# Will this change to a Trainium2 kernel pass its check?

The kernel runs 3 model parts in a row (qformer, siglip, santa) on the 8 cores of one Trainium2 chip. It is written with Tile and Bass and kept as a source tree under src/, which a build step joins into one file. The check builds it, runs it in the instruction-level simulator with the race detector on, and compares the outputs with a reference. The source before the change passes.

## The change

~~~diff
--- a/src/common/arena.py
+++ b/src/common/arena.py
@@ -22,10 +22,11 @@
             self.at[name] = (offset, size)
             offset += size
         self.size = offset
+        self.ping = nc.alloc_sbuf_tensor_at("ping", [16, 8, 16], BF16, offset=self.base + offset)
         self.banks = [nc.alloc_psum_tensor(f"bank{i}", [128, 512], F32) for i in range(8)]
     @staticmethod
     def total():
-        return sum(ZONES.values())
+        return sum(ZONES.values()) + 256
     def place(self, name, zone, at, shape, dtype=BF16):
         start, size = self.at[zone]
         need = mybir.dt.size(dtype)
--- a/src/common/exchange.py
+++ b/src/common/exchange.py
@@ -7,6 +7,11 @@
     def __init__(self, kit, posts):
         self.kit, self.posts = kit, posts
         shared = [ap for aps in posts.values() for ap in aps]
+        tags = [k for k in posts if k in ("parts", "mix3", "parts3", "xn0")]
+        self.ping_to = kit.arena.ping
+        for tag in tags:
+            posts = {**posts, **{f"p{tag}{r}": [] for r in range(8)}}
+        shared = shared + [self.ping_to[:, :, :]]
         self.context = kit.tc.collective(replica_groups=GROUP, shared_outs=shared, sems=len(posts))
         self.cc = self.context.__enter__()
         self.slots = dict(zip(posts, self.cc.sems, strict=True))
@@ -15,6 +20,8 @@
         for kind, dst, src, pattern, sizes in sends:
             form = {kind: pattern, "sizes": sizes}
             total += self.cc.remote_dma_broadcast_einops(dst, src, remote_sem=self.slots[name], **form)
+        if name in ("parts", "mix3", "parts3", "xn0"):
+            self.ping("p" + name, self.ping_to, sends[0][2].tensor[0:16, 0:16] if name != "mix3" else sends[0][2].tensor[0:16, 0, 0:16])
         self.cc.wait_inc(self.slots[name], total, acquire=list(self.posts[name]))
     def swap(self, name, sends):
         for arm in self.kit.tc.SwitchCoreId([mybir.EngineType.Pool], n=NODE):
@@ -33,6 +40,14 @@
             arrivals = [(len(sends(o // 2)), self.route(o, rank)["dma_engine_mask"]) for o in range(rank % 2, CORES, 2)]
             total = sum(n * bin(mask).count("1") for n, mask in arrivals)
             self.cc.wait_inc(slot, total, acquire=list(self.posts[name]))
+    def ping(self, tag, dst, src):
+        for arm in self.kit.tc.SwitchCoreId([mybir.EngineType.Pool], n=NODE):
+            rank = arm.logical % CORES
+            self.cc.remote_dma(dst[:, rank, :], src, remote_sem=self.slots[f"{tag}{rank}"], **self.route(arm.logical, arm.logical - rank))
+            if rank == 0:
+                for r in range(CORES):
+                    n = bin(self.route(r, 0)["dma_engine_mask"]).count("1")
+                    self.cc.wait_inc(self.slots[f"{tag}{r}"], n, acquire=[dst[:, :, :]], block_collective=True)
     def to_first(self, name, sends):
         slot = self.slots[name]
         masks = {rank: self.route(rank, 0)["dma_engine_mask"] for rank in range(CORES)}
~~~

## Review

The change adds a ping tile above the zones and a ping send ahead of the wait in one method of src/common/exchange.py. What does that file do around the sends, the waits and the context?

~~~text
$ cat -n src/common/exchange.py | sed -n '1,80p'
1	from concourse import mybir
2	from concourse.libnrt import PhysicalAddress, get_dma_mask_from_physical, logical_to_physical_core_id
3	from src.common.mesh import CORES
4	GROUP = [list(range(CORES))]
5	NODE = 128
6	class Exchange:
7	    def __init__(self, kit, posts):
8	        self.kit, self.posts = kit, posts
9	        shared = [ap for aps in posts.values() for ap in aps]
10	        self.context = kit.tc.collective(replica_groups=GROUP, shared_outs=shared, sems=len(posts))
11	        self.cc = self.context.__enter__()
12	        self.slots = dict(zip(posts, self.cc.sems, strict=True))
13	    def post(self, name, sends):
14	        total = 0
15	        for kind, dst, src, pattern, sizes in sends:
16	            form = {kind: pattern, "sizes": sizes}
17	            total += self.cc.remote_dma_broadcast_einops(dst, src, remote_sem=self.slots[name], **form)
18	        self.cc.wait_inc(self.slots[name], total, acquire=list(self.posts[name]))
19	    def swap(self, name, sends):
20	        for arm in self.kit.tc.SwitchCoreId([mybir.EngineType.Pool], n=NODE):
21	            route = self.route(arm.logical, arm.logical ^ 1)
22	            for dst, src in sends:
23	                self.cc.remote_dma(dst, src, remote_sem=self.slots[name], **route)
24	            total = len(sends) * bin(route["dma_engine_mask"]).count("1")
25	        self.cc.wait_inc(self.slots[name], total, acquire=list(self.posts[name]))
26	    def to_half(self, name, sends):
27	        slot = self.slots[name]
28	        for arm in self.kit.tc.SwitchCoreId([mybir.EngineType.Pool], n=NODE):
29	            rank = arm.logical % CORES
30	            for other in range(rank % 2, CORES, 2):
31	                for dst, src in sends(rank // 2):
32	                    self.cc.remote_dma(dst, src, remote_sem=slot, **self.route(arm.logical, arm.logical - rank + other))
33	            arrivals = [(len(sends(o // 2)), self.route(o, rank)["dma_engine_mask"]) for o in range(rank % 2, CORES, 2)]
34	            total = sum(n * bin(mask).count("1") for n, mask in arrivals)
35	            self.cc.wait_inc(slot, total, acquire=list(self.posts[name]))
36	    def to_first(self, name, sends):
37	        slot = self.slots[name]
38	        masks = {rank: self.route(rank, 0)["dma_engine_mask"] for rank in range(CORES)}
39	        for arm in self.kit.tc.SwitchCoreId([mybir.EngineType.Pool], n=NODE):
40	            rank = arm.logical % CORES
41	            for dst, src in sends(rank):
42	                self.cc.remote_dma(dst, src, remote_sem=slot, **self.route(arm.logical, arm.logical - rank))
43	            if rank == 0:
44	                total = sum(len(sends(r)) * bin(masks[r]).count("1") for r in range(CORES))
45	                self.cc.wait_inc(slot, total, acquire=list(self.posts[name]))
46	    @staticmethod
47	    def route(here, there):
48	        source, target = logical_to_physical_core_id(here), logical_to_physical_core_id(there)
49	        address = PhysicalAddress.from_phys(target)
50	        mask = get_dma_mask_from_physical(source, target)
51	        return {"pid": address.pnc, "routing_id": address.rid, "dma_engine_mask": mask}
52	    def close(self):
53	        self.context.__exit__(None, None, None)
54	def gather(dst, src, pattern, **sizes):
55	    return "repeat", dst, src, pattern, sizes
56	def scatter(dst, src, pattern, **sizes):
57	    return "rearrange", dst, src, pattern, sizes
~~~

Lines 6 to 57 show one collective context per Exchange, one semaphore per post, and waits only on the named slot. Where is Exchange constructed and used, with which post names, tiles and sends?

~~~text
$ grep -rnE 'Exchange\(|\.post\(|\.swap\(|to_half\(|to_first\(|\.close\(|parts3|mix3|"xn0"|"parts"' src
src/schedule.py:33:        wires = Exchange(kit, one.posts())
src/schedule.py:42:        wires.close()
src/schedule.py:43:        wires = Exchange(kit, two.posts(one))
src/schedule.py:49:        wires.close()
src/schedule.py:50:        wires = Exchange(kit, three.posts(two))
src/schedule.py:57:        wires.close()
src/common/exchange.py:26:    def to_half(self, name, sends):
src/common/exchange.py:36:    def to_first(self, name, sends):
src/qformer/layer.py:38:    wires.post("mix1", [gather(plan.all1_a[:, :, :], plan.mix1_a[:, :], ROWS), gather(plan.all1_b[:, :, :], plan.mix1_b[:, :], ROWS)])
src/qformer/layer.py:48:    wires.swap("keys", source.key_swap(plan))
src/qformer/layer.py:76:    wires.swap("values", source.value_swap(plan))
src/qformer/layer.py:77:def to_half(plan):
src/qformer/layer.py:107:    wires.to_half("mix2", to_half(plan))
src/qformer/layer.py:138:    wires.post("parts", [scatter(plan.parts[:, :], plan.part[:, :], "R (S r) n -> S (R r) n")])
src/qformer/layer.py:153:    wires.post("xn0", [gather(plan.all_xn0[:, :, :], plan.xn0[:, :], "R (t r) n -> S (R r) t n", t=2)])
src/qformer/layer.py:155:    wires.post("y0", [gather(plan.all_y0[:, :, :], plan.y0[:, :], "R (t r) n -> S (R r) t n", t=2)])
src/qformer/plan.py:75:                "parts": bf(128, c.DIM),
src/qformer/plan.py:76:                "xn0": bf(32, c.DIM),
src/qformer/plan.py:90:            "parts": [self.parts[:, :]],
src/qformer/plan.py:91:            "xn0": [self.all_xn0[:, :, :]],
src/santa/layer.py:20:    wires.post("qkv", [scatter(plan.received[:, :, :], plan.sent[:, :], "R (S b) n -> S b R n")])
src/santa/layer.py:35:    wires.post("mix", [gather(plan.all_mix[:, :, :], plan.mix[:, :], ROWS)])
src/santa/layer.py:45:    wires.to_first("y2", lambda rank: [(plan.all_y2[:, rank, :], plan.y2[:, :])])
src/siglip/layer.py:27:    wires.post("mix3", [scatter(plan.all_a[:, :, :], plan.mix_a[:, :, :], "R p S n -> S p R n"), *thin])
src/siglip/layer.py:56:    wires.post("parts3", [scatter(plan.parts[:, :], plan.part[:, :], "R (S r) n -> S (R r) n")])
src/siglip/layer.py:72:    wires.post("xn3", [gather(plan.all_xn3[:, :], plan.xn3[:, :], "R r n -> S (R r) n")])
src/siglip/layer.py:73:    wires.post("cols3", [scatter(plan.x2_cols[:, :], plan.y1_wide[:, :], "R r (S n) -> S (R r) n")])
src/siglip/layer.py:75:    wires.post("y1", [gather(plan.all_y1[:, :, :, :], plan.y1[:, :], "R (t r) n -> S t R r n", t=2)])
src/siglip/plan.py:45:            "mix3": [self.all_a[:, :, :], self.all_b[:, :]],
src/siglip/plan.py:46:            "parts3": [self.parts[:, :]],
~~~

The grep named three Exchange contexts in src/schedule.py and the four tagged posts in src/qformer/layer.py and src/siglip/layer.py. How are the contexts nested in the layers?

~~~text
$ cat -n src/schedule.py | sed -n '1,70p'
1	from concourse import mybir
2	from concourse.bass import ds
3	from src.common.arena import Arena
4	from src.common.consts import Consts
5	from src.common.exchange import Exchange
6	from src.common.kit import Kit
7	from src.common.order import section
8	from src.common.stream import Stream, small
9	from src.qformer import layer as qformer
10	from src.qformer.loads import early_vectors, middle_vectors
11	from src.qformer.loads import late_vectors as qformer_vectors
12	from src.qformer.loads import source as qformer_source
13	from src.qformer.plan import Plan as QformerPlan
14	from src.santa import layer as santa
15	from src.santa.loads import late_vectors as santa_vectors
16	from src.santa.loads import source as santa_source
17	from src.santa.plan import Plan as SantaPlan
18	from src.santa.plan import constants as santa_constants
19	from src.siglip import layer as siglip
20	from src.siglip.loads import late_vectors as siglip_vectors
21	from src.siglip.loads import source as siglip_source
22	from src.siglip.plan import Plan as SiglipPlan
23	def run(tc, ins, outs):
24	    with tc.nc.sbuf_tensor("slab", [128, Arena.total()], mybir.dt.uint8):
25	        kit = Kit(tc, ins, outs, tc.nc.sbuf_base - Arena.total())
26	        kit.consts = Consts(kit)
27	        one = QformerPlan(kit)
28	        two = SiglipPlan(kit, one.end)
29	        three = SantaPlan(kit, two.end, two.pack)
30	        vectors = [*qformer_vectors(kit, one, two.pack), *siglip_vectors(kit, two), *santa_vectors(kit, three)]
31	        loads = [*qformer_source(kit, one), ("vec2", None, vectors), *siglip_source(kit, two), *santa_source(kit, three)]
32	        stream = Stream(kit, loads)
33	        wires = Exchange(kit, one.posts())
34	        start(kit, one, two, three)
35	        stream.batch("w_o")
36	        qformer.self_attention(kit, one, wires)
37	        qformer.source_keys(kit, one, wires)
38	        qformer.first_close(kit, one, wires, stream)
39	        qformer.cross_attention(kit, one, wires)
40	        qformer.feed_forward(kit, one, wires, stream, two.pack)
41	        qformer.hand_over(kit, one, wires, stream)
42	        wires.close()
43	        wires = Exchange(kit, two.posts(one))
44	        qformer.rows_out(kit, one, wires)
45	        siglip.attend(kit, two, wires, stream, one.all_xn0)
46	        qformer.output(kit, one)
47	        siglip.feed_forward(kit, two, wires, stream, one.all_y0)
48	        siglip.hand_over(kit, two, wires, three)
49	        wires.close()
50	        wires = Exchange(kit, three.posts(two))
51	        siglip.rows_out(kit, two, wires)
52	        santa.columns(kit, three, wires, two.all_xn3)
53	        gate = santa.attend(kit, three, wires)
54	        stream.pause(gate)
55	        siglip.output(kit, two)
56	        santa.finish(kit, three, wires, two.x2_cols)
57	        wires.close()
58	        santa.output(kit, three)
59	def start(kit, one, two, three):
60	    with section(kit, "start") as s:
61	        read = s.op("dve", (), kit.dve.memset, three.own32[:, ds(kit.half["dve"], 1)], 0.0)
62	        first, rest = early_vectors(kit, one)
63	        small(s, "vec0", "act", first)
64	        small(s, "vec1", "act", [*rest, *middle_vectors(kit, one)])
65	        kit.consts.build(s)
66	        two.pack.clear(s)
67	        blank = s.op("pool", (), kit.pool.memset, three.all_y2[:, :, :], 0.0)
68	        s.keep([blank], three.all_y2)
69	        s.wait("pool", read)
70	        santa_constants(s, three)
~~~

The memory side: the change to src/common/arena.py adds 256 to the arena total and a tensor at the end of the zones, and src/schedule.py line 24 sizes the slab by Arena.total(). What are the zone sizes in bytes, and where does the end of the zones fall relative to the slab?

~~~text
$ cat -n src/common/arena.py | sed -n '1,60p'
1	from concourse import mybir
2	BF16, F32 = mybir.dt.bfloat16, mybir.dt.float32
3	ZONES = {
4	    "const": 5120,
5	    "vec": 23552,
6	    "act": 21760,
7	    "a0": 22528,
8	    "a1": 22528,
9	    "a2": 26880,
10	    "a3": 18432,
11	    "a4": 9216,
12	    "kv": 7168,
13	    "row": 11264,
14	    "wire": 33792,
15	    "out": 4096,
16	}
17	class Arena:
18	    def __init__(self, nc, slab):
19	        self.nc, self.base, self.at = nc, slab, {}
20	        offset = 0
21	        for name, size in ZONES.items():
22	            self.at[name] = (offset, size)
23	            offset += size
24	        self.size = offset
25	        self.banks = [nc.alloc_psum_tensor(f"bank{i}", [128, 512], F32) for i in range(8)]
26	    @staticmethod
27	    def total():
28	        return sum(ZONES.values())
29	    def place(self, name, zone, at, shape, dtype=BF16):
30	        start, size = self.at[zone]
31	        need = mybir.dt.size(dtype)
32	        for n in shape[1:]:
33	            need *= n
34	        assert at % 32 == 0 and at + need <= size, (name, zone, at, need, size)
35	        return self.nc.alloc_sbuf_tensor_at(name, list(shape), dtype, offset=self.base + start + at)
36	    def line_up(self, zone, items, at=0):
37	        placed = {}
38	        for name, (shape, dtype) in items.items():
39	            placed[name] = self.place(name, zone, at, shape, dtype)
40	            need = mybir.dt.size(dtype)
41	            for n in shape[1:]:
42	                need *= n
43	            at += (need + 31) // 32 * 32
44	        return placed
45	    def f32(self, bank):
46	        return self.banks[bank][:, :]
47	    def bf16(self, bank):
48	        return self.banks[bank][:, :].bitcast(BF16)
~~~

The grep placed parts at line 138 and xn0 at line 153 of src/qformer/layer.py. What follows each wait?

~~~text
$ cat -n src/qformer/layer.py | sed -n '95,165p'
95	        shared = cross.spread(s, plan, 2, exps[2])
96	        turned.append(cross.turn(s, plan, 2, 4, shared)("act"))
97	        mixed = cross.mix(s, plan, (5, 6), turned)
98	        s.keep([mixed[0]], plan.mix2_a)
99	        s.keep([mixed[1]], plan.mix2_b)
100	        s.banks([mixed[0]], 5)
101	        s.banks([mixed[1]], 6)
102	        s.banks([exps[2][1]], 0, 1, 7)
103	        s.banks([turned[1]], 2, 3)
104	        s.banks([turned[2]], 4)
105	        s.rest(plan.x1T, plan.w_cq, plan.cq_a, plan.cq_b, plan.ck_a, plan.ck_b, plan.cv, plan.cp, plan.cpT)
106	        s.rest(plan.b_cq, plan.b_cv, plan.norm_c, plan.norm_c16, *plan.soft.tensors, kit.consts.eye, kit.consts.zeros, kit.consts.spill)
107	    wires.to_half("mix2", to_half(plan))
108	def feed_forward(kit, plan, wires, stream, pack):
109	    consts = kit.consts
110	    with section(kit, "feed_forward") as s:
111	        rows = (0, 1)
112	        close.residual(s, plan, rows, plan.b_co, turned=plan.x1T)
113	        pack.turn(s, 2)
114	        sums, banks = (4, 7), (5, 6, 0, 1, 2, 3)
115	        mlp.start(s, plan, sums)
116	        warm(s, 12, 3)
117	        projected = close.project(s, plan, rows, plan.mixT2, plan.w_co)
118	        gate = s.gate(projected[0])
119	        normed = close.norm(s, plan, rows, (2, 3), projected, plan.x2T, plan.norm_c, lambda: warm(s, 14, 5))
120	        hid = [mlp.up(s, plan, pack, 0, banks[0], normed), mlp.up(s, plan, pack, 1, banks[1])]
121	        mlp.residual(s, plan, sums)
122	        for m in range(2, 6):
123	            hid.append(mlp.up(s, plan, pack, m, banks[m]))
124	            mlp.down(s, plan, m - 2, sums, hid[m - 2])
125	        mlp.down(s, plan, 4, sums, hid[4])
126	        summed = mlp.down(s, plan, 5, sums, hid[5])
127	        preload(s, kit.ACT.Exp)
128	        out = mlp.finish(s, plan, sums, summed)
129	        s.keep(out, plan.part)
130	        s.banks([out[0]], 4)
131	        s.banks([out[1]], 7)
132	        s.banks([hid[5]], 5, 6, 0, 1, 3)
133	        s.rest(plan.x1T, plan.x2T, plan.mixT2, plan.xn, plan.w_co, plan.w_up, plan.w_down, plan.hid)
134	        s.rest(plan.b_co, plan.b_down, pack.cols, plan.norm_c, *plan.stats.tensors, *consts.close, *consts.quarter)
135	        s.rest(consts.zeros, consts.spill)
136	        s.banks([hid[5]], 2)
137	    stream.batch("w_down a of siglip", gate)
138	    wires.post("parts", [scatter(plan.parts[:, :], plan.part[:, :], "R (S r) n -> S (R r) n")])
139	def hand_over(kit, plan, wires, stream):
140	    consts = kit.consts
141	    with section(kit, "fold") as s:
142	        warm(s, 10, 0)
143	        summed, rows = fold.rows(s, plan, (5, 6))
144	        gate = s.gate(summed)
145	        warm(s, 20, 1)
146	        done = fold.hand_over(s, plan, after.EPS, rows)
147	        s.keep(rows, plan.y0)
148	        s.keep([done], plan.xn0)
149	        s.banks([done], 0, 1, 5, 6)
150	        s.rest(plan.parts, plan.rows, plan.y0, plan.g_m, plan.b_m, *plan.stats.tensors[:4])
151	        s.rest(consts.fold, consts.power, consts.zeros)
152	    stream.batch("w_down b of siglip", gate)
153	    wires.post("xn0", [gather(plan.all_xn0[:, :, :], plan.xn0[:, :], "R (t r) n -> S (R r) t n", t=2)])
154	def rows_out(kit, plan, wires):
155	    wires.post("y0", [gather(plan.all_y0[:, :, :], plan.y0[:, :], "R (t r) n -> S (R r) t n", t=2)])
156	def output(kit, plan):
157	    rows = kit.outs[0][:, :].rearrange("(t p) n -> p t n", t=2)
158	    kit.sp.dma_start(rows, plan.all_y0[:, :, :])
~~~

The grep placed mix3 at line 27 and parts3 at line 56 of src/siglip/layer.py. What are the sources of those sends, and what follows each wait?

~~~text
$ cat -n src/siglip/layer.py | sed -n '1,80p'
1	from src.common.exchange import gather, scatter
2	from src.common.matmul import preload, warm
3	from src.common.order import section
4	from src.santa import attention as keys_ahead
5	from src.santa import config as after
6	from src.siglip import attention, close, fold, mlp
7	from src.siglip import config as c
8	def attend(kit, plan, wires, stream, received):
9	    with section(kit, "siglip_attention") as s:
10	        warm(s, 14, 0)
11	        arrived = attention.arrive(s, plan, received)
12	        gate = s.gate(arrived[0])
13	        q_out, k_out, v_done, scored = attention.project(s, plan, arrived)
14	        turned, exps, mixed = attention.attend(s, plan, scored, v_done)
15	        preload(s, kit.ACT.Gelu_apprx_tanh)
16	        evacuated, copied = attention.send_copies(s, plan, mixed)
17	        s.keep(copied, plan.mix_a, plan.mix_b)
18	        for n, bank in enumerate((1, 2, 5, 6)):
19	            s.banks([turned[n]], bank)
20	        s.banks([evacuated[0]], 4)
21	        s.banks([evacuated[1]], 3)
22	        s.banks([exps[3]], 7, 0)
23	        s.rest(received, plan.hT, plan.w_q, plan.w_k, plan.w_v, plan.q, plan.k, plan.v, plan.p, plan.pT)
24	        s.rest(plan.pack.cols, *plan.soft.tensors, kit.consts.eye, kit.consts.zeros, kit.consts.spill)
25	    stream.batch("w_o of siglip", gate)
26	    thin = [scatter(plan.all_b[h::2, :], plan.mix_b[h * 32 : h * 32 + 8, :, :], "R i S n -> S (i R) n") for h in range(2)]
27	    wires.post("mix3", [scatter(plan.all_a[:, :, :], plan.mix_a[:, :, :], "R p S n -> S p R n"), *thin])
28	def feed_forward(kit, plan, wires, stream, all_y0):
29	    with section(kit, "siglip_feed_forward") as s:
30	        rows = (5, 6, 7)
31	        picked = close.pick(s, plan, all_y0)
32	        close.residual(s, plan, rows, picked)
33	        sums, banks = (3, 4, 2), (6, 7, 0, 1, 5)
34	        mlp.start(s, plan, sums)
35	        warm(s, 10, 0)
36	        projected = close.project(s, plan, rows)
37	        gate = s.gate(projected[0])
38	        kept, normed = close.norm(s, plan, rows, (0, 1, 7), projected, lambda: warm(s, 14, 1))
39	        hid = [mlp.up(s, plan, 0, banks[0], each=normed), mlp.up(s, plan, 1, banks[1])]
40	        mlp.residual(s, plan, sums, kept)
41	        for m in range(2, c.HIDDEN_TILES):
42	            hid.append(mlp.up(s, plan, m, banks[m % 5], [hid[m - 5]] if m >= 5 else ()))
43	            mlp.down(s, plan, m - 2, sums, hid[m - 2])
44	        for m in (c.HIDDEN_TILES - 2, c.HIDDEN_TILES - 1):
45	            summed = mlp.down(s, plan, m, sums, hid[m])
46	        preload(s, kit.ACT.Exp)
47	        out = mlp.finish(s, plan, sums, summed)
48	        s.keep(out, plan.part)
49	        for mark, bank in zip(out, sums):
50	            s.banks([mark], bank)
51	        s.banks([hid[-1]], *banks)
52	        s.rest(all_y0, plan.x, plan.x1, plan.xn, plan.hmT, plan.hid, plan.all_a, plan.all_b, plan.w_o, plan.w_up, plan.w_down)
53	        s.rest(plan.b_o, plan.b_down, plan.pack.cols, *plan.stats.tensors)
54	        s.rest(*kit.consts.close, *kit.consts.quarter, kit.consts.zeros, kit.consts.spill)
55	    stream.batch("w_o of santa", gate)
56	    wires.post("parts3", [scatter(plan.parts[:, :], plan.part[:, :], "R (S r) n -> S (R r) n")])
57	def hand_over(kit, plan, wires, next_plan):
58	    with section(kit, "siglip_fold") as s:
59	        keys = keys_ahead.past_keys(s, next_plan, (0, 1), (6, 7), "act")
60	        rows = fold.rows(s, plan, (3, 4, 2))
61	        warm(s, 16, 0)
62	        done = fold.hand_over(s, plan, after.EPS, rows)
63	        wide = fold.widen(s, plan, rows)
64	        s.keep([done], plan.xn3)
65	        s.keep(rows, plan.y1)
66	        s.keep([wide], plan.y1_wide)
67	        s.banks(rows, 3, 4, 2)
68	        s.banks([done], 0)
69	        s.banks(keys, 6, 7)
70	        s.rest(plan.parts, plan.y1, next_plan.k, next_plan.kT, *plan.stats.tensors[:4])
71	        s.rest(kit.consts.fold, kit.consts.eye, kit.consts.power, kit.consts.zeros)
72	    wires.post("xn3", [gather(plan.all_xn3[:, :], plan.xn3[:, :], "R r n -> S (R r) n")])
73	    wires.post("cols3", [scatter(plan.x2_cols[:, :], plan.y1_wide[:, :], "R r (S n) -> S (R r) n")])
74	def rows_out(kit, plan, wires):
75	    wires.post("y1", [gather(plan.all_y1[:, :, :, :], plan.y1[:, :], "R (t r) n -> S t R r n", t=2)])
76	def output(kit, plan):
77	    kit.sp.dma_start(kit.outs[1][:, :], plan.all_y1[:, :, :, :].rearrange("t R r n -> (t R r) n"))
~~~

Printed lines show: the ping tile lies past all zones; parts and xn0 share one context, mix3 and parts3 the next, so each pair writes the same ping bytes. Open hazards: SBUF space, a second ping write unordered with the first, and rank 0's eight waits with an acquire of the whole tile. Which lib files define collective, wait_inc and remote_dma?

~~~text
$ grep -rnE 'def (collective|wait_inc|remote_dma|remote_dma_broadcast_einops|alloc_sbuf_tensor_at|sbuf_tensor|SwitchCoreId)\b|block_collective|shared_outs' lib/concourse
(library or docs, not printed)
~~~

The same hazards need the documented rules as well: how the collective handshake, the acquire list and the block_collective flag are described. Which docs pages mention them?

~~~text
$ grep -rnE 'block_collective|wait_inc|shared_outs|acquire|race detector|remote_dma' docs
(library or docs, not printed)
~~~

The greps pointed to lib/concourse/tile.py lines 607 to 806 for the collective's class and wait_inc. What does the class promise about a buffer written again within one collective, and about executed waits?

~~~text
$ cat -n lib/concourse/tile.py | sed -n '585,664p'
(library or docs, not printed)
~~~

The same grep result pointed to the example and the wait_inc rules from line 665 of lib/concourse/tile.py. What exactly does a wait with block_collective=True execute and acquire?

~~~text
$ cat -n lib/concourse/tile.py | sed -n '665,744p'
(library or docs, not printed)
~~~

The same grep result pointed to line 746 of lib/concourse/tile.py for what a blocking wait executes. What dependencies does it set?

~~~text
$ cat -n lib/concourse/tile.py | sed -n '745,824p'
(library or docs, not printed)
~~~

The tile.py lines answer that a blocking wait executes on Pool and holds back, on the core that runs it, what the same collective sends, signals or waits for afterwards; that core's later accesses to the acquired buffers wait for the arrivals as well. Still open is the ping of xn0 over the ping of parts in the same bytes, with no read line that orders the second behind the landing of the first at a sender other than core 0. The two ping writes of one sender also need a hardware rule. What do the docs state about order between DMAs on one ring or queue, and about write-after-write into the same bytes?

~~~text
$ grep -rnE 'same (ring|queue)|ring order|FIFO|write.after.write|WAW|in order on' docs/trainium-docs/engines/05-dma-engines.md
(library or docs, not printed)
~~~

For a sender other than core 0, no read line orders the second ping behind the landing of the first. The SBUF limit stays unread. Does the changed kernel report a data race?

## Verdict

1. The change adds a ping tile of 256 bytes per partition past the zones. Inside post, for the four tagged posts, between the broadcasts and their wait, each core sends 16x16 values into its slice of core 0's ping; core 0 executes eight waits.
2. Memory: Arena.total() grows from 206336 to 206592 bytes together with the slab (src/schedule.py lines 24 and 25), so the tile has bytes of its own. The capacity was not read: open, weighed low.
3. Counts: each sender and tag has its own slot, and the wait uses the mask from sender to core 0, so the totals match.
4. Deadlock: each ping follows its core's own broadcasts, and core 0 has issued its broadcasts before it blocks, so no ping needs anything that core 0 withholds.
5. The risk that weighs most: parts and xn0 share context one, mix3 and parts3 share context two, and both pings of a pair write the same slice. Core 0's wait for the first ping orders only core 0. Another core sends its second ping after its own parts or mix3 arrivals, and core 0 sent its share of those before that wait. No handshake lies between. A shared queue is no guarantee by the DMA page, though ring order in the detector was not settled. Between the contexts the ready signal orders the writes. The check likely reports a data race.

Forecast: data race.

## The check

~~~text
tile_stack_qformer_siglip_santa.py: 38 modules, 1741 lines
E   concourse.bass_interp.WorkerRaceCondition: Worker process crashed during simulation: 1 (exit code 1)
E   Worker 1 raised bass_rust.RaceCondition: Multi-core race on timed_kernel/ping_94: prior op issued by core 1, current op issued by core 1 (detected on core 0)
E   WRITE(timed_kernel/ping_94) without proper synchronization with prior op WRITE(timed_kernel/ping_94) that updates collective_7_88 to 16, but this WRITE only waited on collective_7_88 >= 0.
E   Prior Instruction I-2650 :  PL RemoteDMAHostgenTriggerAnt wait:S[monotonic_255]>=R[Pool_monotonic_255_cnt] out=[dt.bfloat16@timed_kernel/ping_94_set+16:[[128, 16], [1, 16]]] in=[dt.bfloat16@timed_kernel/part_150_set:[[768, 16], [1, 16]]] local_sem_update=SyncUpdate(sync_type='semaphore', id=138, ant_name='DMAHOSTGEN3_88', update_mode='sem-add-imm', update_value=16, update_reg=None) dma_engine_masks=[65535] alu_ops=[0] n_srcs=[1] n_dsts=[1] dst_core_ids=[4] dst_routing_ids=[0] dst_write_sems=[120] dst_write_sem_names=['collective_7_88'] src_core_ids=[256] src_read_sems=[256] src_read_sem_names=['']  layer=timed_kernel
E   Current Instruction I-2987 :  PL RemoteDMAHostgenTriggerAnt wait:S[monotonic_255]>=R[Pool_monotonic_255_cnt] out=[dt.bfloat16@timed_kernel/ping_94_set+16:[[128, 16], [1, 16]]] in=[dt.bfloat16@timed_kernel/xn0_152_set:[[768, 16], [1, 16]]] local_sem_update=SyncUpdate(sync_type='semaphore', id=136, ant_name='DMAHOSTGEN1_88', update_mode='sem-add-imm', update_value=16, update_reg=None) dma_engine_masks=[65535] alu_ops=[0] n_srcs=[1] n_dsts=[1] dst_core_ids=[4] dst_routing_ids=[0] dst_write_sems=[128] dst_write_sem_names=['collective_15_88'] src_core_ids=[256] src_read_sems=[256] src_read_sem_names=['']  layer=timed_kernel
E   Prior WRITE AP: PhysicalAccessPattern(ap=[[128, 16], [1, 16]], offset=16, dtype=dt.bfloat16, dynamic_ap_info=None, memref='timed_kernel/ping_94', memsetref='timed_kernel/ping_94_set', shape_register=None, bass_ap=None)
E   Current WRITE AP: PhysicalAccessPattern(ap=[[128, 16], [1, 16]], offset=16, dtype=dt.bfloat16, dynamic_ap_info=None, memref='timed_kernel/ping_94', memsetref='timed_kernel/ping_94_set', shape_register=None, bass_ap=None)
E   Shadow view of prior WRITE:794
E   Shadow view of current WRITE:794
E   Prior Instruction Traceback:
E     File "test_sim_stack_qformer_siglip_santa.py", line 1161, in test_tile_stack_qformer_siglip_santa
E       _rtest()
E     File "test_sim_stack_qformer_siglip_santa.py", line 867, in test_tile_stack_qformer_siglip_santa
E       _ret = tile_stack_qformer_siglip_santa_kernel(tc, ins, outs)
E     File "src/main.py:6, in tile_stack_qformer_siglip_santa_kernel
E       schedule__run(tc, ins, outs)
E     File "src/schedule.py:40, in schedule__run
E       qformer_layer__feed_forward(kit, one, wires, stream, two.pack)
E     File "src/qformer/layer.py:138, in qformer_layer__feed_forward
E       wires.post("parts", [common_exchange__scatter(plan.parts[:, :], plan.part[:, :], "R (S r) n -> S (R r) n")])
E     File "src/common/exchange.py:24, in post
E       self.ping("p" + name, self.ping_to, sends[0][2].tensor[0:16, 0:16] if name != "mix3" else sends[0][2].tensor[0:16, 0, 0:16])
E     File "src/common/exchange.py:46, in ping
E       self.cc.remote_dma(dst[:, rank, :], src, remote_sem=self.slots[f"{tag}{rank}"], **self.route(arm.logical, arm.logical - rank))
E     File "concourse/tile.py", line 1128, in remote_dma
E   Current Instruction Traceback:
E     File "test_sim_stack_qformer_siglip_santa.py", line 1161, in test_tile_stack_qformer_siglip_santa
E       _rtest()
E     File "test_sim_stack_qformer_siglip_santa.py", line 867, in test_tile_stack_qformer_siglip_santa
E       _ret = tile_stack_qformer_siglip_santa_kernel(tc, ins, outs)
E     File "src/main.py:6, in tile_stack_qformer_siglip_santa_kernel
E       schedule__run(tc, ins, outs)
E     File "src/schedule.py:41, in schedule__run
E       qformer_layer__hand_over(kit, one, wires, stream)
E     File "src/qformer/layer.py:153, in qformer_layer__hand_over
E       wires.post("xn0", [common_exchange__gather(plan.all_xn0[:, :, :], plan.xn0[:, :], "R (t r) n -> S (R r) t n", t=2)])
E     File "src/common/exchange.py:24, in post
E       self.ping("p" + name, self.ping_to, sends[0][2].tensor[0:16, 0:16] if name != "mix3" else sends[0][2].tensor[0:16, 0, 0:16])
E     File "src/common/exchange.py:46, in ping
E       self.cc.remote_dma(dst[:, rank, :], src, remote_sem=self.slots[f"{tag}{rank}"], **self.route(arm.logical, arm.logical - rank))
E     File "concourse/tile.py", line 1128, in remote_dma
1 failed
~~~

## Finding the cause

The run answers yes: core 1's xn0 ping writes the bytes of its parts ping (offset 16 in both) without a wait on collective_7. The slots of context one were accepted, as the run started. What is the exact text of the changed constructor and post?

~~~text
$ cat -n src/common/exchange.py | sed -n '6,51p'
6	class Exchange:
7	    def __init__(self, kit, posts):
8	        self.kit, self.posts = kit, posts
9	        shared = [ap for aps in posts.values() for ap in aps]
10	        tags = [k for k in posts if k in ("parts", "mix3", "parts3", "xn0")]
11	        self.ping_to = kit.arena.ping
12	        for tag in tags:
13	            posts = {**posts, **{f"p{tag}{r}": [] for r in range(8)}}
14	        shared = shared + [self.ping_to[:, :, :]]
15	        self.context = kit.tc.collective(replica_groups=GROUP, shared_outs=shared, sems=len(posts))
16	        self.cc = self.context.__enter__()
17	        self.slots = dict(zip(posts, self.cc.sems, strict=True))
18	    def post(self, name, sends):
19	        total = 0
20	        for kind, dst, src, pattern, sizes in sends:
21	            form = {kind: pattern, "sizes": sizes}
22	            total += self.cc.remote_dma_broadcast_einops(dst, src, remote_sem=self.slots[name], **form)
23	        if name in ("parts", "mix3", "parts3", "xn0"):
24	            self.ping("p" + name, self.ping_to, sends[0][2].tensor[0:16, 0:16] if name != "mix3" else sends[0][2].tensor[0:16, 0, 0:16])
25	        self.cc.wait_inc(self.slots[name], total, acquire=list(self.posts[name]))
26	    def swap(self, name, sends):
27	        for arm in self.kit.tc.SwitchCoreId([mybir.EngineType.Pool], n=NODE):
28	            route = self.route(arm.logical, arm.logical ^ 1)
29	            for dst, src in sends:
30	                self.cc.remote_dma(dst, src, remote_sem=self.slots[name], **route)
31	            total = len(sends) * bin(route["dma_engine_mask"]).count("1")
32	        self.cc.wait_inc(self.slots[name], total, acquire=list(self.posts[name]))
33	    def to_half(self, name, sends):
34	        slot = self.slots[name]
35	        for arm in self.kit.tc.SwitchCoreId([mybir.EngineType.Pool], n=NODE):
36	            rank = arm.logical % CORES
37	            for other in range(rank % 2, CORES, 2):
38	                for dst, src in sends(rank // 2):
39	                    self.cc.remote_dma(dst, src, remote_sem=slot, **self.route(arm.logical, arm.logical - rank + other))
40	            arrivals = [(len(sends(o // 2)), self.route(o, rank)["dma_engine_mask"]) for o in range(rank % 2, CORES, 2)]
41	            total = sum(n * bin(mask).count("1") for n, mask in arrivals)
42	            self.cc.wait_inc(slot, total, acquire=list(self.posts[name]))
43	    def ping(self, tag, dst, src):
44	        for arm in self.kit.tc.SwitchCoreId([mybir.EngineType.Pool], n=NODE):
45	            rank = arm.logical % CORES
46	            self.cc.remote_dma(dst[:, rank, :], src, remote_sem=self.slots[f"{tag}{rank}"], **self.route(arm.logical, arm.logical - rank))
47	            if rank == 0:
48	                for r in range(CORES):
49	                    n = bin(self.route(r, 0)["dma_engine_mask"]).count("1")
50	                    self.cc.wait_inc(self.slots[f"{tag}{r}"], n, acquire=[dst[:, :, :]], block_collective=True)
51	    def to_first(self, name, sends):
~~~

The output shows that a slab of 206592 bytes per partition was accepted. A second ping area would need 256 bytes more. What SBUF capacity per partition do the docs state?

~~~text
$ grep -rnE '(192|208|224|207|206) ?Ki?B|usable|per.partition (capacity|size)|reserved' docs/trainium-docs/memories/01-sbuf.md
(library or docs, not printed)
~~~

The earlier listing showed no tagged post in the santa files; whether the third context's posts hold one of the four names is still open. Which names does src/santa/plan.py list?

~~~text
$ grep -rnE 'def posts|": \[' src/santa/plan.py
33:    def posts(self, before):
35:            "y1": [before.all_y1[:, :, :, :]],
36:            "qkv": [self.received[:, :, :]],
37:            "mix": [self.all_mix[:, :, :]],
38:            "y2": [self.all_y2[:, :, :]],
~~~

A second area means that other readers of the ping tile matter. Which lines over the whole of src use the ping tile or its name?

~~~text
$ grep -rnE 'ping\b|ping_to|pings' src
src/common/arena.py:25:        self.ping = nc.alloc_sbuf_tensor_at("ping", [16, 8, 16], BF16, offset=self.base + offset)
src/common/exchange.py:11:        self.ping_to = kit.arena.ping
src/common/exchange.py:14:        shared = shared + [self.ping_to[:, :, :]]
src/common/exchange.py:24:            self.ping("p" + name, self.ping_to, sends[0][2].tensor[0:16, 0:16] if name != "mix3" else sends[0][2].tensor[0:16, 0, 0:16])
src/common/exchange.py:43:    def ping(self, tag, dst, src):
~~~

The last grep shows the lines that name the ping tile or the method: the allocation at src/common/arena.py line 25 and lines 11, 14, 24 and 43 of src/common/exchange.py; lines 46 and 50 there reach the tile as dst. The SBUF page gives about 207.87 KiB usable, more than the 206848 bytes needed, and the santa plan lists no tagged name. Does one ping area per tag within a context cure the race?

The message names two WRITEs of core 1 into core 0's ping tile, both at offset 16. The first is the parts ping (src/qformer/layer.py line 138), which raises collective_7; the second is the xn0 ping (line 153). Both tags belong to the first Exchange context and reach line 46 of src/common/exchange.py with the one tile of line 11. The eight waits of line 50 run on core 0, so core 1 does not learn from them that its first write has landed. Between the two pings core 1 depends on core 0's parts broadcast, which core 0 issued before it blocked. Its second ping therefore has no order after the first. Line 24, with one ping_to for all tags, set it off; mix3 and parts3 share it likewise.

~~~diff
--- a/src/common/arena.py
+++ b/src/common/arena.py
@@ -22,11 +22,11 @@
             self.at[name] = (offset, size)
             offset += size
         self.size = offset
-        self.ping = nc.alloc_sbuf_tensor_at("ping", [16, 8, 16], BF16, offset=self.base + offset)
+        self.pings = [nc.alloc_sbuf_tensor_at(f"ping{k}", [16, 8, 16], BF16, offset=self.base + offset + 256 * k) for k in range(2)]
         self.banks = [nc.alloc_psum_tensor(f"bank{i}", [128, 512], F32) for i in range(8)]
     @staticmethod
     def total():
-        return sum(ZONES.values()) + 256
+        return sum(ZONES.values()) + 512
     def place(self, name, zone, at, shape, dtype=BF16):
         start, size = self.at[zone]
         need = mybir.dt.size(dtype)
--- a/src/common/exchange.py
+++ b/src/common/exchange.py
@@ -8,10 +8,10 @@
         self.kit, self.posts = kit, posts
         shared = [ap for aps in posts.values() for ap in aps]
         tags = [k for k in posts if k in ("parts", "mix3", "parts3", "xn0")]
-        self.ping_to = kit.arena.ping
+        self.ping_to = dict(zip(tags, kit.arena.pings))
         for tag in tags:
             posts = {**posts, **{f"p{tag}{r}": [] for r in range(8)}}
-        shared = shared + [self.ping_to[:, :, :]]
+        shared = shared + [to[:, :, :] for to in self.ping_to.values()]
         self.context = kit.tc.collective(replica_groups=GROUP, shared_outs=shared, sems=len(posts))
         self.cc = self.context.__enter__()
         self.slots = dict(zip(posts, self.cc.sems, strict=True))
@@ -21,7 +21,7 @@
             form = {kind: pattern, "sizes": sizes}
             total += self.cc.remote_dma_broadcast_einops(dst, src, remote_sem=self.slots[name], **form)
         if name in ("parts", "mix3", "parts3", "xn0"):
-            self.ping("p" + name, self.ping_to, sends[0][2].tensor[0:16, 0:16] if name != "mix3" else sends[0][2].tensor[0:16, 0, 0:16])
+            self.ping("p" + name, self.ping_to[name], sends[0][2].tensor[0:16, 0:16] if name != "mix3" else sends[0][2].tensor[0:16, 0, 0:16])
         self.cc.wait_inc(self.slots[name], total, acquire=list(self.posts[name]))
     def swap(self, name, sends):
         for arm in self.kit.tc.SwitchCoreId([mybir.EngineType.Pool], n=NODE):
~~~

The check likely passes: within a context each tag writes its own area, and before the second context reuses the areas, core 0's ready signal follows its executed waits for all pings of the first. The larger slab fits. The remaining risk is the reuse of the areas across the two contexts.

~~~text
tile_stack_qformer_siglip_santa.py: 38 modules, 1741 lines
Relative error of output 0 in the simulator: 4.840e-03
Relative error of output 1 in the simulator: 5.903e-03
Relative error of output 2 in the simulator: 6.651e-03
1 passed
~~~

The fix was run again with one part left out at a time (lines of the changed kernel):
- src/common/arena.py:25: needed; without it: E   AttributeError: 'common_arena__Arena' object has no attribute 'pings'. Did you mean: 'ping'?
- src/common/arena.py:29: not needed, the check passes without it.
- src/common/exchange.py:11: needed; without it: E   AttributeError: 'common_arena__Arena' object has no attribute 'ping'. Did you mean: 'pings'?
- src/common/exchange.py:14: needed; without it: E   KeyError: (slice(None, None, None), slice(None, None, None), slice(None, None, None))
- src/common/exchange.py:24: needed; without it: E   KeyError: (slice(None, None, None), 6, slice(None, None, None))

What is left of the fix, which passes:

~~~diff
--- a/src/common/arena.py
+++ b/src/common/arena.py
@@ -22,7 +22,7 @@
             self.at[name] = (offset, size)
             offset += size
         self.size = offset
-        self.ping = nc.alloc_sbuf_tensor_at("ping", [16, 8, 16], BF16, offset=self.base + offset)
+        self.pings = [nc.alloc_sbuf_tensor_at(f"ping{k}", [16, 8, 16], BF16, offset=self.base + offset + 256 * k) for k in range(2)]
         self.banks = [nc.alloc_psum_tensor(f"bank{i}", [128, 512], F32) for i in range(8)]
     @staticmethod
     def total():
--- a/src/common/exchange.py
+++ b/src/common/exchange.py
@@ -8,10 +8,10 @@
         self.kit, self.posts = kit, posts
         shared = [ap for aps in posts.values() for ap in aps]
         tags = [k for k in posts if k in ("parts", "mix3", "parts3", "xn0")]
-        self.ping_to = kit.arena.ping
+        self.ping_to = dict(zip(tags, kit.arena.pings))
         for tag in tags:
             posts = {**posts, **{f"p{tag}{r}": [] for r in range(8)}}
-        shared = shared + [self.ping_to[:, :, :]]
+        shared = shared + [to[:, :, :] for to in self.ping_to.values()]
         self.context = kit.tc.collective(replica_groups=GROUP, shared_outs=shared, sems=len(posts))
         self.cc = self.context.__enter__()
         self.slots = dict(zip(posts, self.cc.sems, strict=True))
@@ -21,7 +21,7 @@
             form = {kind: pattern, "sizes": sizes}
             total += self.cc.remote_dma_broadcast_einops(dst, src, remote_sem=self.slots[name], **form)
         if name in ("parts", "mix3", "parts3", "xn0"):
-            self.ping("p" + name, self.ping_to, sends[0][2].tensor[0:16, 0:16] if name != "mix3" else sends[0][2].tensor[0:16, 0, 0:16])
+            self.ping("p" + name, self.ping_to[name], sends[0][2].tensor[0:16, 0:16] if name != "mix3" else sends[0][2].tensor[0:16, 0, 0:16])
         self.cc.wait_inc(self.slots[name], total, acquire=list(self.posts[name]))
     def swap(self, name, sends):
         for arm in self.kit.tc.SwitchCoreId([mybir.EngineType.Pool], n=NODE):
~~~

## Why

In the changed kernel, both pings of the first Exchange context wrote one ping tile of core 0. The run reported a RaceCondition: core 1's xn0 ping (src/qformer/layer.py line 153) wrote the bytes at offset 16 that its parts ping (line 138) also writes, having waited only on collective_7 >= 0. The eight executed waits of src/common/exchange.py stand in the arm of rank 0, so core 1 does not execute them. With a ping tile for each tag of a context, the check passed. The mix3 and parts3 pings shared the tile likewise, but the runs did not isolate that pair. In these runs, two pings of one core into the same remote bytes within one context, with no wait at the sender for the first, failed; pings with a tile for each tag within a context held.

Read before the verdict: src/common/exchange.py:1-80, src/schedule.py:1-70, src/common/arena.py:1-60, src/qformer/layer.py:95-165, src/siglip/layer.py:1-80, lib/concourse/tile.py:585-664, lib/concourse/tile.py:665-744, lib/concourse/tile.py:745-824.
